# Will this change to a Trainium2 kernel pass its check?

The kernel runs 3 model parts in a row (tinystar, lstm, stablelm) on the 8 cores of one Trainium2 chip. It is written with Tile and Bass and kept as a source tree under src/, which a build step joins into one file. The check builds it, runs it in the instruction-level simulator with the race detector on, and compares the outputs with a reference. The source before the change passes.

## The change

~~~diff
--- a/src/common/order.py
+++ b/src/common/order.py
@@ -47,6 +47,9 @@
     def alone(self, c, lane, *tensors):
         self.hand(lane, *tensors)
         lane.mark(lane.engine.copy(c.spark[:], c.minus_half[:]) if lane is self.act else lane.engine.engine_nop())
+    def hold(self, lane, n, *tensors):
+        self.hands.append((lane, n, tensors))
+        self.sp.engine.keepalive_nop([self.sp.engine.lower_ap(t[:]) for t in tensors])
     def early(self, lane, *tensors):
         lane.engine.clobber_nop([lane.engine.lower_ap(t[:]) for t in tensors])
     def give(self, what, lane, n=None):
--- a/src/common/warm.py
+++ b/src/common/warm.py
@@ -5,4 +5,9 @@
     if n:
         s.pe.mark(last)
         s.done(s.pe, arena.pairs[bank // 2])
+def pace(s, arena, bank, lhs, rhs, n, cycles=240):
+    for _ in range(n):
+        s.pe.wait_self()
+        s.lanes.nc.tensor.nop(cycle_cnt=cycles)
+        warm(s, arena, bank, lhs, rhs, 1)
 
--- a/src/duet.py
+++ b/src/duet.py
@@ -1,7 +1,7 @@
 from src.common import norm
 from src.common.order import Section
 from src.common.types import Act
-from src.common.warm import warm
+from src.common.warm import pace
 from src.lstm import cell, project, start, steps
 from src.stablelm import attend, heads, load, output
 class Duet:
@@ -23,11 +23,13 @@
         self.drive(0, range(4), (1,))(s)
     def columns(self, s):
         load.columns(s, self.arena, self.c, self.sl, 4)
-    def warm(self, n):
+    def pace(self, n, bank=5):
         def piece(s):
-            warm(s, self.arena, 5, self.c.ident[:], self.ls.w_back[:, 0, :], n)
+            pace(s, self.arena, bank, self.c.ident[:], self.ls.w_back[:, 0, :], n)
             s.done(s.pe, self.c.ident)
         return piece
+    def stored(self, *tensors):
+        return lambda s: s.hold(s.dve, s.stated, *tensors)
     def own_inputs(self, s):
         project.own_columns(s, self.c, self.ls, s.dve)
     def own_rows(self, *steps):
@@ -43,8 +45,6 @@
                 project.rows(s, self.arena, self.c, self.ls, n, 7, s.dve)
             project.first_rows(s, self.arena, self.ls, n, 6)
         return piece
-    def turned(self, s):
-        heads.turned(s, self.arena, self.c, self.sl)
     def own_columns(self, s):
         load.own_input(s, self.c, self.sl, self.own)
     def qkv(self, part):
@@ -72,24 +72,25 @@
     def finished(self, half):
         return lambda s: self.decode.finish(s, half)
     def pieces(self):
-        low, high = (0, 1), (2, 3)
+        low, high, y0, y1 = (0, 1), (2, 3), list(self.outputs.y0.values()), self.outputs.y1
         return (
-            (self.second_drive, self.pump(3), self.drive(1, low), self.turn(6)),
-            (self.drive(1, high), self.own_inputs, self.columns, self.pump(2), self.first_rows(0), self.drive(2, low), self.turn(2), self.decode.prepare),
-            (self.first_rows(1), self.pump(2, behind=True), self.drive(2, high), self.turn(4)),
-            (self.turned, self.qkv(0), self.qkv(1), self.rotate),
-            (self.own_columns, self.pump(4), self.queries, self.drive(3, low + high), self.scores(0), self.rows(0), self.own_rows(2)),
-            (self.pump(4), self.scores(1), self.scores(2), self.rows(1), self.weigh(0), self.weigh(1), self.rows(2), self.spread(0), self.spread(1),
-             self.own_rows(3)),
-            (self.pump(2), self.scores(3), self.rows(3), self.weigh(2), self.weigh(3), self.mixed(0), self.spread(2), self.spread(3), self.own_rows(4)),
-            (self.qkv(2), self.mixed(1), self.taken(0), self.finished(0), self.own_rows(5, 6), self.mixed(2), self.mixed(3)),
+            (self.second_drive, self.pump(3), self.drive(1, (0,)), self.pace(1), self.drive(1, (1,)), self.pace(3), self.turn(6)),
+            (self.drive(1, high), self.own_inputs, self.pump(2), self.drive(2, low), self.first_rows(0), self.columns, self.pace(3), self.turn(2)),
+            (self.first_rows(1), self.pump(2, behind=True), self.drive(2, high), self.pace(5), self.decode.prepare, self.turn(4)),
+            (self.drive(3, low), self.pace(1), self.drive(3, high), self.own_rows(2), self.stored(*y0[:2])),
+            (self.own_columns, self.pump(2), self.qkv(0), self.qkv(1), self.rotate, self.own_rows(3), self.pace(1)),
+            (self.pump(4), self.qkv(2), self.queries, self.scores(0), self.rows(0), self.scores(1), self.pace(1, 3), self.stored(*y0[2:4])),
+            (self.pump(4), self.scores(2), self.own_rows(4), self.rows(1), self.weigh(0), self.scores(3), self.weigh(1), self.rows(2), self.rows(3), self.spread(0),
+             self.spread(1), self.mixed(0)),
+            (self.weigh(2), self.weigh(3), self.own_rows(5), self.mixed(1), self.taken(0), self.finished(0), self.spread(2),
+             self.spread(3), self.own_rows(6), self.mixed(2), self.mixed(3), self.stored(*y0[4:], *y1[:2])),
         )
     def sends(self):
         ls, sl, out = self.ls, self.sl, self.outputs
         first = lambda n, *rows: [lambda: self.exchange.to_first(*(out.rows(ls, i) for i in rows), kept=[out.tokens(ls, n)])]
         store = lambda *ns: [lambda: out.store_tokens(*ns)]
-        return (first(0), first(1), [lambda: self.exchange.gather(sl.x[:], ls.first[:])], first(2) + store(0, 1), first(3), first(4, 0) + store(2, 3),
-                first(5) + [lambda: out.store_rows(0)], store(4, 5))
+        return (first(0), first(1), [lambda: self.exchange.gather(sl.x[:], ls.first[:])], first(2) + store(0, 1), first(3, 0), first(4) + store(2, 3),
+                first(5, 1), store(4, 5) + [lambda i=i: out.store_rows(i) for i in range(2)])
     def run(self, outputs):
         self.outputs = outputs
         lanes, arena, c, ls, sl = self.lanes, self.arena, self.c, self.ls, self.sl
@@ -101,12 +102,12 @@
             self.keys.turn(s, 6)
         for n, (pieces, sends) in enumerate(zip(self.pieces(), self.sends())):
             steps.run(lanes, arena, c, ls, n, self.exchange, pieces, sends, self.rows_beside if n == 2 else None)
-            if n == 2:
+            if n == 3:
                 with Section(lanes, "statistics") as s:
                     heads.statistics(s, sl)
                 norm.power(lanes, c, sl, self.exchange.cc.last_trigger)
                 with Section(lanes, "centre") as s:
-                    heads.centre(s, sl)
+                    heads.turned(s, arena, c, sl, heads.centre(s, sl))
         with Section(lanes, "mix") as s:
             self.taken(1)(s)
             self.finished(1)(s)
@@ -115,11 +116,11 @@
             self.exchange.gather(sl.mixall[half][:].rearrange("p r u b -> p r (u b)"), sl.mixt[half][:].rearrange("p u b -> p (u b)"))
         output.run(lanes, arena, sl, 0)
         output.run(lanes, arena, sl, 1)
-        rows = [outputs.rows(ls, i) for i in (1, 2, 3)]
+        rows = [outputs.rows(ls, i) for i in (2, 3)]
         last = [(sl.y2all[half][part], sl.y2[half][part], lambda r, half=half, part=part: sl.y2all[half][part, r, :], range(8))
                 for half, part in enumerate((slice(0, 64), slice(64, 128)))]
-        self.exchange.to_first(*rows, *last, settle=ls.y0[:])
-        for i in (1, 2, 3):
+        self.exchange.to_first(rows[0], last[0], rows[1], last[1], settle=ls.y0[:])
+        for i in (2, 3):
             outputs.store_rows(i)
         for half in range(2):
             outputs.store_last(sl.y2all[half], half)
--- a/src/lstm/steps.py
+++ b/src/lstm/steps.py
@@ -24,8 +24,8 @@
         cell.advance(s, arena, p, i, t, add)
         s.give(p.w_back.name, s.pe)
         s.done(s.pe, p.w_back, state, arena.pairs[i % 2])
-        s.sp.wait(s.dve, s.dve.n)
-        lanes.nc.sync.nop()
+        s.stated = s.dve.n
+        s.sp.wait(s.dve, s.stated)
         for piece in pieces:
             piece(s)
     exchange.gather(p.state[n][:], p.send[t][:])
--- a/src/outputs.py
+++ b/src/outputs.py
@@ -26,5 +26,5 @@
             self.nc.sync.dma_start(out=rows, in_=self.y1[i][:, t, :].rearrange("(r b) n -> r b n", r=8), cond=self.pid < 1)
     def store_last(self, y2, half):
         rows = slice(half * 64, half * 64 + 64)
-        self.nc.sync.dma_start(out=self.outs[2][rows, :], in_=y2[rows].rearrange("b r n -> b (r n)"), cond=self.pid < 1)
+        self.nc.scalar.dma_start(out=self.outs[2][rows, :], in_=y2[rows].rearrange("b r n -> b (r n)"), cond=self.pid < 1)
 
--- a/src/schedule.py
+++ b/src/schedule.py
@@ -33,7 +33,7 @@
         for load in loads:
             load.over(slots[slot])
     return [*first, *second[:3], w_back, w_in, h0a, h0b, b_in, w_own, *second[3:], c0, *values[:2], *keys[:12], *w_q, *keys[12:15], *w_v, *w_k,
-            keys[15], *values[2:8], *values[10:12], *w_o, *values[8:10], *values[12:]]
+            keys[15], *values[2:12], *w_o, *values[12:]]
 def run(tc, ins, outs):
     nc = tc.nc
     arena, lanes = Arena(nc), Lanes(tc, DMAS)
--- a/src/stablelm/attend.py
+++ b/src/stablelm/attend.py
@@ -14,8 +14,10 @@
             lane.wait(other, n)
     def prepare(self, s):
         for t in (self.p.qx, *self.p.px):
-            s.dve.mark(self.nc.vector.memset(t[:], 0.0))
-        s.done(s.dve, self.p.qx, *self.p.px)
+            out = t[:].rearrange("p a b c -> p (a b c)").rearrange("p (a n) -> p a n", n=2 * P)
+            zero = self.c.ones[:].unsqueeze(1).to_broadcast([P, out.shape[1], 2 * P])
+            s.act.mark(self.nc.scalar.activation(out, zero, Act.Copy, scale=0.0))
+        s.done(s.act, self.p.qx, self.c.ones, *self.p.px)
     def scores(self, s, g):
         nc, p, bank = self.nc, self.p, SCORES[g]
         s.claim(s.pe, bank, ("gates", bank // 2))
--- a/src/stablelm/heads.py
+++ b/src/stablelm/heads.py
@@ -8,13 +8,12 @@
     norm.finish_stats(s, p, EPS, p.x, norm.beside(p.x[:]))
 def centre(s, p):
     out, x = p.xn[:].rearrange("p (r n) -> p r n", n=P), norm.features(p.x[:])
-    for h in range(2):
-        norm.centre(s, out[:, 4 * h:4 * h + 4], x[:, 4 * h:4 * h + 4], p)
+    ready = [norm.centre(s, out[:, 4 * h:4 * h + 4], x[:, 4 * h:4 * h + 4], p) for h in range(2)]
     s.done(s.dve, p.mv, p.rstd, p.xn, p.x)
-def turned(s, arena, c, p):
+    return max(ready)
+def turned(s, arena, c, p, ready):
     for h, lane in enumerate((s.dve, s.act)):
-        s.claim(s.pe, 6 + h)
-        n = moves.turn(s, c, arena.bank16(6 + h), [p.xn[:, k * P:(k + 1) * P] for k in TURNED[h]])
+        n = norm.turn(s, c, 6 + h, arena.bank16(6 + h), [p.xn[:, k * P:(k + 1) * P] for k in TURNED[h]], ready)
         lane.wait(s.pe, n)
         scaled(s, lane, arena, p, h)
     s.done(s.pe, p.xn, c.ident, arena.pairs[3])
~~~

## Review

The change adds a hold function to the section order, reorders pieces and moves statistics after step 3. What does a step run in src/lstm/steps.py around the changed wait?

~~~text
$ cat -n src/lstm/steps.py | sed -n '1,60p'
1	from src.common.order import Section
2	from src.common.warm import warm
3	from src.lstm import cell
4	from src.lstm.config import OUT
5	def run(lanes, arena, c, p, n, exchange, pieces, after, beside=None):
6	    i, t = divmod(n, 2)
7	    with Section(lanes, f"step{n}") as s:
8	        s.early(s.pe, arena.pairs[i % 2])
9	        s.early(s.act, p.gate, p.prod, arena.pairs[i % 2])
10	        s.early(s.dve, p.gate, p.prod, *p.cell, p.send[t])
11	        state = p.state[n - 1] if n else p.h0t
12	        if n == 0:
13	            for q in cell.ORDER:
14	                cell.back(s, arena, p, 0, 0, q, state)
15	            warm(s, arena, 4, c.ident[:], p.w_back[:, 0, :], 8)
16	            s.done(s.pe, c.ident)
17	        def add(q):
18	            if q == OUT and beside:
19	                beside(s)
20	            if n == 0:
21	                cell.drive(s, arena, c, p, 0, (q,), (0,))
22	                return s.pe.n
23	            return s.pe.mark(cell.back(s, arena, p, i, t, q, state))
24	        cell.advance(s, arena, p, i, t, add)
25	        s.give(p.w_back.name, s.pe)
26	        s.done(s.pe, p.w_back, state, arena.pairs[i % 2])
27	        s.sp.wait(s.dve, s.dve.n)
28	        lanes.nc.sync.nop()
29	        for piece in pieces:
30	            piece(s)
31	    exchange.gather(p.state[n][:], p.send[t][:])
32	    for piece in after:
33	        piece()
~~~

The steps file gates the sync lane at line 27 and adds a nop at line 28. What do the pieces of src/duet.py from line 80 on, the sends and run contain?

~~~text
$ cat -n src/duet.py | sed -n '80,127p'
80	            (self.turned, self.qkv(0), self.qkv(1), self.rotate),
81	            (self.own_columns, self.pump(4), self.queries, self.drive(3, low + high), self.scores(0), self.rows(0), self.own_rows(2)),
82	            (self.pump(4), self.scores(1), self.scores(2), self.rows(1), self.weigh(0), self.weigh(1), self.rows(2), self.spread(0), self.spread(1),
83	             self.own_rows(3)),
84	            (self.pump(2), self.scores(3), self.rows(3), self.weigh(2), self.weigh(3), self.mixed(0), self.spread(2), self.spread(3), self.own_rows(4)),
85	            (self.qkv(2), self.mixed(1), self.taken(0), self.finished(0), self.own_rows(5, 6), self.mixed(2), self.mixed(3)),
86	        )
87	    def sends(self):
88	        ls, sl, out = self.ls, self.sl, self.outputs
89	        first = lambda n, *rows: [lambda: self.exchange.to_first(*(out.rows(ls, i) for i in rows), kept=[out.tokens(ls, n)])]
90	        store = lambda *ns: [lambda: out.store_tokens(*ns)]
91	        return (first(0), first(1), [lambda: self.exchange.gather(sl.x[:], ls.first[:])], first(2) + store(0, 1), first(3), first(4, 0) + store(2, 3),
92	                first(5) + [lambda: out.store_rows(0)], store(4, 5))
93	    def run(self, outputs):
94	        self.outputs = outputs
95	        lanes, arena, c, ls, sl = self.lanes, self.arena, self.c, self.ls, self.sl
96	        start.send_inputs(ls, self.exchange)
97	        with Section(lanes, "start_state") as s:
98	            start.start_state(s, arena, c, ls)
99	            c.table(s, Act.Exp)
100	            load.small(s, self.ins, sl, self.vectors)
101	            self.keys.turn(s, 6)
102	        for n, (pieces, sends) in enumerate(zip(self.pieces(), self.sends())):
103	            steps.run(lanes, arena, c, ls, n, self.exchange, pieces, sends, self.rows_beside if n == 2 else None)
104	            if n == 2:
105	                with Section(lanes, "statistics") as s:
106	                    heads.statistics(s, sl)
107	                norm.power(lanes, c, sl, self.exchange.cc.last_trigger)
108	                with Section(lanes, "centre") as s:
109	                    heads.centre(s, sl)
110	        with Section(lanes, "mix") as s:
111	            self.taken(1)(s)
112	            self.finished(1)(s)
113	            self.own_rows(7)(s)
114	        for half in range(2):
115	            self.exchange.gather(sl.mixall[half][:].rearrange("p r u b -> p r (u b)"), sl.mixt[half][:].rearrange("p u b -> p (u b)"))
116	        output.run(lanes, arena, sl, 0)
117	        output.run(lanes, arena, sl, 1)
118	        rows = [outputs.rows(ls, i) for i in (1, 2, 3)]
119	        last = [(sl.y2all[half][part], sl.y2[half][part], lambda r, half=half, part=part: sl.y2all[half][part, r, :], range(8))
120	                for half, part in enumerate((slice(0, 64), slice(64, 128)))]
121	        self.exchange.to_first(*rows, *last, settle=ls.y0[:])
122	        for i in (1, 2, 3):
123	            outputs.store_rows(i)
124	        for half in range(2):
125	            outputs.store_last(sl.y2all[half], half)
~~~

The tables show drive(3) moves to step 3, and pace(1, 3) in step 5 aims at bank 3, so who owns bank 3 is a first hazard. How does src/lstm/cell.py order drive, back and advance on the gate banks?

~~~text
$ cat -n src/lstm/cell.py | sed -n '1,80p'
1	from src.common.types import P, Act, Alu
2	from src.lstm.config import CELL, FORGET, FT, IN, KT, OUT, SEQS
3	ORDER = (FORGET, IN, CELL, OUT)
4	def gate(arena, i, t, q):
5	    bank = t if q in (FORGET, CELL) else 1 - t
6	    return arena.bank(2 * (i % 2) + bank)[:, q * SEQS:(q + 1) * SEQS]
7	def fold(s, p):
8	    both = p.w_in[:, 0:2, :]
9	    s.dve.mark(s.lanes.nc.vector.tensor_tensor(both, both, p.w_in[:, FT:KT, :], Alu.add))
10	    s.hand(s.dve, p.w_in)
11	def drive(s, arena, c, p, i, quarters, steps=(0, 1)):
12	    nc = s.lanes.nc
13	    s.claim(s.pe, ("gates", i % 2))
14	    for q in quarters:
15	        for t in steps:
16	            out = gate(arena, i, t, q)
17	            for k in range(FT):
18	                nc.tensor.matmul(out, lhsT=p.w_in[:, k, q * P:(q + 1) * P], rhs=p.inputs(2 * i + t, k), start=i > 0 and q == IN and k == 0, stop=False,
19	                                 skip_group_check=True)
20	            last = nc.tensor.matmul(out, lhsT=p.b_in[:, q * P:(q + 1) * P], rhs=c.ones[:, 0:SEQS], start=False, stop=False, skip_group_check=True)
21	    s.pe.mark(last)
22	    s.done(s.pe, p.w_in, p.b_in, *(p.xt[min(2 * i + t, 1)] for t in steps), c.ones, arena.pairs[i % 2])
23	def back(s, arena, p, i, t, q, state):
24	    for k in range(KT):
25	        last = s.lanes.nc.tensor.matmul(gate(arena, i, t, q), lhsT=p.w_back[:, k, q * P:(q + 1) * P], rhs=state[:, k, :],
26	                                        start=i + t == 0 and q in (FORGET, IN) and k == 0, stop=k == KT - 1, skip_group_check=True)
27	    return last
28	def advance(s, arena, p, i, t, add):
29	    nc = s.lanes.nc
30	    old, new = p.cell[t], p.cell[1 - t]
31	    over = {CELL: FORGET, OUT: IN}
32	    read = {}
33	    for q in ORDER:
34	        if q in over:
35	            s.pe.wait(s.act, read[over[q]])
36	        s.act.wait(s.pe, add(q))
37	        read[q] = s.act.mark(nc.scalar.activation(p.gate[:, q, :], gate(arena, i, t, q), Act.Tanh, scale=1.0 if q == CELL else 0.5))
38	        if q == FORGET:
39	            s.dve.wait(s.act, read[q])
40	            s.dve.mark(nc.vector.scalar_tensor_tensor(p.prod[:, 1, :], p.gate[:, q, :], 1.0, old[:], Alu.add, Alu.mult))
41	        if q == CELL:
42	            s.dve.wait(s.act, read[q])
43	            s.dve.mark(nc.vector.scalar_tensor_tensor(p.prod[:, 0, :], p.gate[:, IN, :], 1.0, p.gate[:, q, :], Alu.add, Alu.mult))
44	            s.dve.wait_self()
45	            summed = s.dve.mark(nc.vector.tensor_tensor(p.prod[:, 1, :], p.prod[:, 0, :], p.prod[:, 1, :], Alu.add))
46	    s.give(("gates", i % 2), s.act)
47	    s.done(s.act, arena.pairs[i % 2])
48	    s.act.wait(s.dve, summed)
49	    n = s.act.mark(nc.scalar.activation(p.prod[:, 0, :], p.prod[:, 1, :], Act.Tanh, scale=0.5))
50	    s.dve.wait(s.act, read[OUT])
51	    s.dve.mark(nc.vector.tensor_scalar(p.gate[:, OUT, :], p.gate[:, OUT, :], 0.5, 0.5, Alu.mult, Alu.add))
52	    s.dve.wait_self()
53	    s.dve.mark(nc.vector.tensor_scalar(new[:], p.prod[:, 1, :], 0.5, None, Alu.mult))
54	    s.dve.wait(s.act, n)
55	    s.hand(s.act, p.gate, p.prod)
56	    s.dve.mark(nc.vector.tensor_tensor(p.send[t][:], p.gate[:, OUT, :], p.prod[:, 0, :], Alu.mult))
57	    s.hand(s.dve, p.send[t])
58	    s.hand(s.dve, p.gate, p.prod, *p.cell, skip=1)
~~~

Cell.py line 6 puts the gates of i=3 in banks 2 and 3, and drive fills them without any later refill. Which columns and flags does the warm matmul of bank 3 use in src/common/warm.py?

~~~text
$ cat -n src/common/warm.py | sed -n '1,12p'
1	def warm(s, arena, bank, lhs, rhs, n):
2	    s.claim(s.pe, bank)
3	    for _ in range(n):
4	        last = s.lanes.nc.tensor.matmul(arena.bank(bank), lhsT=lhs, rhs=rhs, start=True, stop=True)
5	    if n:
6	        s.pe.mark(last)
7	        s.done(s.pe, arena.pairs[bank // 2])
~~~

What are SEQS, the gate quarter numbers and the arena bank map?

~~~text
$ grep -rnE 'SEQS =|SEQS,|IN, |FORGET.*=|def bank|def bank16|pairs =|self\.pairs|class Arena|bank32' src
src/outputs.py:2:from src.lstm.config import SEQS, STEPS
src/outputs.py:9:        self.y1 = [nc.dram_tensor(f"y1all{i}", [SEQS, 2, 8 * P], BF16) for i in range(STEPS // 2)]
src/outputs.py:25:            rows = self.outs[1][first:first + SEQS, :].rearrange("(b r) n -> r b n", r=8)
src/tinystar/ffn.py:15:def bank(arena, h):
src/tinystar/ffn.py:73:    pairs = arena.pairs
src/common/arena.py:23:class Arena:
src/common/arena.py:28:        self.pairs = [nc.alloc_psum_tensor(f"banks{2 * i}{2 * i + 1}", [P, 1024], F32) for i in range(4)]
src/common/arena.py:34:    def bank(self, i, n=1):
src/common/arena.py:36:        return self.pairs[i // 2][:, first:first + 512 * n]
src/common/arena.py:37:    def bank16(self, i, n=1):
src/lstm/config.py:1:STEPS, SEQS, HID = 8, 96, 1024
src/lstm/config.py:5:IN, FORGET, CELL, OUT = range(4)
src/lstm/start.py:32:    n = s.pe.mark(nc.tensor.transpose(ps[:, 0:SEQS], p.c0[:], c.ident[0:SEQS, 0:SEQS]))
src/lstm/project.py:6:FIRST = (slice(0, SEQS), slice(SEQS, P))
src/lstm/project.py:13:    lane.mark(copy(p.natural[:].rearrange("p (b r) -> p r b", r=8), c.ident[0:SEQS, 0:SEQS].rearrange("p (r b) -> p r b", r=8)))
src/lstm/project.py:18:    ps = arena.bank(bank)[0:SEQS, 0:P]
src/lstm/cell.py:2:from src.lstm.config import CELL, FORGET, FT, IN, KT, OUT, SEQS
src/lstm/cell.py:3:ORDER = (FORGET, IN, CELL, OUT)
src/lstm/cell.py:26:                                        start=i + t == 0 and q in (FORGET, IN) and k == 0, stop=k == KT - 1, skip_group_check=True)
src/lstm/cell.py:43:            s.dve.mark(nc.vector.scalar_tensor_tensor(p.prod[:, 0, :], p.gate[:, IN, :], 1.0, p.gate[:, q, :], Alu.add, Alu.mult))
src/lstm/plan.py:3:from src.lstm.config import AHEAD, FT, HID, KT, PER, SEQS, STEPS
src/lstm/plan.py:22:        self.y1 = [act.take(f"ls_y1{i}", [SEQS, 2, P], BF16) for i in range(4)]
src/lstm/plan.py:27:        self.natural = const.take("ls_natural", [SEQS, SEQS], BF16)
src/lstm/plan.py:32:        self.h0 = [keys.take(f"ls_h0{i}", [SEQS, HID // 2], BF16) for i in range(2)]
src/lstm/plan.py:34:        self.c0 = late.take("ls_c0", [SEQS, P], BF16)
~~~

Bank ownership leads to the decode. Which banks and waits do the scores, rows, weigh and spread functions in src/stablelm/attend.py use?

~~~text
$ cat -n src/stablelm/attend.py | sed -n '1,80p'
1	from src.common import moves
2	from src.common.types import P, Act, Alu, Axis
3	from src.stablelm.config import CHUNK, E, HEADS, OWN, PARTS, PER, SCALE
4	from src.stablelm.heads import regroup
5	SCORES = MIX = (4, 5, 0, 1)
6	class Decode:
7	    def __init__(self, nc, arena, c, p):
8	        self.nc, self.arena, self.c, self.p = nc, arena, c, p
9	        self.counts = {}
10	    def note(self, s, lane, *key):
11	        self.counts.setdefault((s, *key), []).append((lane, lane.n))
12	    def follow(self, s, lane, *key):
13	        for other, n in self.counts.get((s, *key), ()):
14	            lane.wait(other, n)
15	    def prepare(self, s):
16	        for t in (self.p.qx, *self.p.px):
17	            s.dve.mark(self.nc.vector.memset(t[:], 0.0))
18	        s.done(s.dve, self.p.qx, *self.p.px)
19	    def scores(self, s, g):
20	        nc, p, bank = self.nc, self.p, SCORES[g]
21	        s.claim(s.pe, bank, ("gates", bank // 2))
22	        ps = self.arena.bank(bank)[:, 0:P].rearrange("p (h b) -> p h b", b=PER)
23	        for keys in p.keys[PARTS * g:PARTS * (g + 1)]:
24	            s.claim(s.pe, ("turned", keys.name))
25	        self.follow(s, s.pe, "queries")
26	        for b in range(g * PER, (g + 1) * PER):
27	            keys = p.keys[b // CHUNK]
28	            for t in range(2):
29	                last = nc.tensor.matmul(ps[:, :, b % PER], lhsT=keys[:, b % CHUNK, :, t], rhs=p.qx[:, t, :, b], start=b % PER + t == 0,
30	                                        stop=b % PER + t == PER, skip_group_check=True)
31	        s.pe.mark(last)
32	        self.note(s, s.pe, "scored", g)
33	        for keys in p.keys[PARTS * g:PARTS * (g + 1)]:
34	            s.give(keys.name, s.pe)
35	        s.done(s.pe, p.qx, self.arena.pairs[bank // 2], *p.keys[PARTS * g:PARTS * (g + 1)])
36	    def turned_scores(self, g):
37	        return self.arena.bank(SCORES[g])[:, P:2 * P]
38	    def rows(self, s, *groups):
39	        p, counts = self.p, []
40	        for g in groups:
41	            self.follow(s, s.act, "scored", g)
42	            counts.append(moves.copy(s, s.act, p.scores[:, g, :], self.arena.bank(SCORES[g])[:, 0:P]))
43	            s.done(s.act, p.scores, self.arena.pairs[SCORES[g] // 2])
44	        for g, n in zip(groups, counts):
45	            s.pe.wait(s.act, n)
46	            s.pe.mark(self.nc.tensor.transpose(self.turned_scores(g), p.scores[:, g, :], self.c.ident32[:]))
47	            self.note(s, s.pe, "rows", g)
48	            s.done(s.pe, p.scores, self.arena.pairs[SCORES[g] // 2], self.c.ident32)
49	    def weigh(self, s, g):
50	        nc, p, pair = self.nc, self.p, self.arena.pairs[SCORES[g] // 2]
51	        col = lambda i: p.stat[:, i, g:g + 1]
52	        self.follow(s, s.dve, "rows", g)
53	        s.dve.mark(nc.vector.reduce_max(col(1), self.turned_scores(g), axis=Axis.X))
54	        s.dve.wait_self()
55	        n = s.dve.mark(nc.vector.tensor_scalar(col(1), col(1), col(0), -SCALE, Alu.max, Alu.mult))
56	        s.act.wait(s.dve, n)
57	        s.act.mark(nc.scalar.activation(p.weights[:, g, :], self.turned_scores(g), Act.Exp, bias=col(1), scale=SCALE, accum_out=col(3)))
58	        s.act.mark(nc.scalar.activation(col(2), col(0), Act.Exp, bias=col(1), scale=SCALE))
59	        s.give(SCORES[g], s.act)
60	        self.note(s, s.act, "weighed", g)
61	        s.done(s.dve, p.stat, pair)
62	        s.done(s.act, p.stat, p.weights, pair)
63	    def spread(self, s, g):
64	        nc, p = self.nc, self.p
65	        col = lambda i: p.stat[:, i, g:g + 1]
66	        self.follow(s, s.dve, "weighed", g)
67	        s.dve.mark(nc.vector.tensor_tensor(col(4), col(3), col(2), Alu.add))
68	        s.dve.wait_self()
69	        s.dve.mark(nc.vector.reciprocal(col(4), col(4)))
70	        s.dve.wait_self()
71	        s.dve.mark(nc.vector.tensor_scalar(p.weights[:, g, :], p.weights[:, g, :], col(4), None, Alu.mult))
72	        s.dve.mark(nc.vector.tensor_tensor(col(5), col(2), col(4), Alu.mult))
73	        s.dve.wait_self()
74	        s.dve.mark(nc.vector.transpose(p.back[:, g, :], p.weights[:, g, :]))
75	        s.dve.wait_self()
76	        src = p.back[:, g, :].rearrange("p (r s b) -> p r s b", r=2, s=2)
77	        out = p.px[g][:].rearrange("p r (h s) b -> p h r s b", s=2)
78	        s.act.wait(s.dve, s.dve.n)
79	        for h in range(HEADS):
80	            rows = slice(h * PER, (h + 1) * PER)
~~~

Warm.py line 4 writes a full bank with start=True, arena.py line 36 makes a bank 512 columns, and SEQS is 96 with four quarters: bank 3 holds gates of i=3. Do any other lines of src call drive, back or gate?

~~~text
$ grep -rnE '\bdrive\(|second_drive|\bback\(|\bgate\(|warm\(|pairs\[1\]|bank\(3|bank\(2' src
src/duet.py:20:    def drive(self, i, quarters, step=(0, 1)):
src/duet.py:21:        return lambda s: cell.drive(s, self.arena, self.c, self.ls, i, quarters, step)
src/duet.py:22:    def second_drive(self, s):
src/duet.py:23:        self.drive(0, range(4), (1,))(s)
src/duet.py:26:    def warm(self, n):
src/duet.py:28:            warm(s, self.arena, 5, self.c.ident[:], self.ls.w_back[:, 0, :], n)
src/duet.py:77:            (self.second_drive, self.pump(3), self.drive(1, low), self.turn(6)),
src/duet.py:78:            (self.drive(1, high), self.own_inputs, self.columns, self.pump(2), self.first_rows(0), self.drive(2, low), self.turn(2), self.decode.prepare),
src/duet.py:79:            (self.first_rows(1), self.pump(2, behind=True), self.drive(2, high), self.turn(4)),
src/duet.py:81:            (self.own_columns, self.pump(4), self.queries, self.drive(3, low + high), self.scores(0), self.rows(0), self.own_rows(2)),
src/tinystar/start.py:40:        warm(s, arena, 0, c.ident[E:P, :], p.qt[E:P, 0, :], 8)
src/tinystar/project.py:79:        warm(s, arena, 5, c.ident[:], w[:, 0, 0:512], 10)
src/tinystar/ffn.py:16:    return arena.bank(2 + h)[:, 0:PARTS[h].stop - PARTS[h].start]
src/tinystar/ffn.py:23:    s.done(s.pe, arena.pairs[1])
src/tinystar/ffn.py:32:            s.done(s.dve, arena.pairs[1])
src/tinystar/ffn.py:35:            s.done(s.act, arena.pairs[1])
src/tinystar/ffn.py:39:            s.done(lane, arena.pairs[1])
src/tinystar/ffn.py:42:    awake = lambda n: warm(s, arena, 0, c.ident[:], rhs, n)
src/tinystar/ffn.py:87:        warm(s, arena, 0, c.ident[:], ups[0][:, 0, 0:512], 3)
src/tinystar/ffn.py:100:        warm(s, arena, 2, c.ident[:], ups[0][:, 0, 0:512], 3)
src/tinystar/ffn.py:111:        warm(s, arena, 0, c.ident[:], downs[1][:, 0, 0:512], 4)
src/tinystar/ffn.py:114:        s.done(s.pe, pairs[1])
src/tinystar/attend.py:57:        ps = self.arena.bank(3)[E:E + 1, :]
src/tinystar/attend.py:140:        warm(s, arena, 4, c.ident[:], p.qt[:, 0, :], 3)
src/tinystar/attend.py:159:                    warm(s, arena, bank, c.ident[:], p.kvall[l][:].rearrange("p r n -> p (r n)")[:, 0:512], 1)
src/tinystar/attend.py:172:        warm(s, arena, 0, c.ident[:], p.qt[:, 0, :], 3)
src/common/warm.py:1:def warm(s, arena, bank, lhs, rhs, n):
src/lstm/cell.py:4:def gate(arena, i, t, q):
src/lstm/cell.py:6:    return arena.bank(2 * (i % 2) + bank)[:, q * SEQS:(q + 1) * SEQS]
src/lstm/cell.py:11:def drive(s, arena, c, p, i, quarters, steps=(0, 1)):
src/lstm/cell.py:16:            out = gate(arena, i, t, q)
src/lstm/cell.py:23:def back(s, arena, p, i, t, q, state):
src/lstm/cell.py:25:        last = s.lanes.nc.tensor.matmul(gate(arena, i, t, q), lhsT=p.w_back[:, k, q * P:(q + 1) * P], rhs=state[:, k, :],
src/lstm/cell.py:37:        read[q] = s.act.mark(nc.scalar.activation(p.gate[:, q, :], gate(arena, i, t, q), Act.Tanh, scale=1.0 if q == CELL else 0.5))
src/lstm/steps.py:14:                cell.back(s, arena, p, 0, 0, q, state)
src/lstm/steps.py:15:            warm(s, arena, 4, c.ident[:], p.w_back[:, 0, :], 8)
src/lstm/steps.py:21:                cell.drive(s, arena, c, p, 0, (q,), (0,))
src/lstm/steps.py:23:            return s.pe.mark(cell.back(s, arena, p, i, t, q, state))
src/stablelm/output.py:8:        ps, pair = arena.bank(2 + 2 * half)[rows, 0:OWN], arena.pairs[1 + half]
src/stablelm/attend.py:122:        ps = self.arena.bank(2 + half)[rows, 0:OWN]
(42 lines in all)
~~~

Which columns does arena.bank(3) cover in src/common/arena.py?

~~~text
$ cat -n src/common/arena.py | sed -n '1,45p'
1	from src.common.types import BF16, F32, P, U8
2	KB = 1024
3	SIZES = {F32: 4, BF16: 2, U8: 1}
4	REGIONS = {
5	    "const": (0, 17 * KB),
6	    "act": (17 * KB, 47616),
7	    "ring": (17 * KB + 47616, 63 * KB),
8	    "raw": (80 * KB + 47616, 16 * KB),
9	    "keys": (96 * KB + 47616, 64 * KB + 128),
10	}
11	END = 160 * KB + 47616 + 128
12	class Region:
13	    def __init__(self, arena, name, start, size):
14	        self.arena, self.name, self.at, self.end = arena, name, start, start + size
15	    def take(self, name, shape, dtype):
16	        size = SIZES[dtype]
17	        for n in shape[1:]:
18	            size *= n
19	        at = self.at
20	        self.at += -(-size // 32) * 32
21	        assert self.at <= self.end, f"{name} ends {self.at - self.end} bytes behind region {self.name}"
22	        return self.arena.place(name, shape, dtype, at)
23	class Arena:
24	    def __init__(self, nc):
25	        self.nc = nc
26	        self.base = -(-nc.sbuf_base // 32) * 32
27	        self.slab = nc.alloc_sbuf_tensor("arena", [P, END + 32], U8)
28	        self.pairs = [nc.alloc_psum_tensor(f"banks{2 * i}{2 * i + 1}", [P, 1024], F32) for i in range(4)]
29	    def place(self, name, shape, dtype, at):
30	        return self.nc.alloc_sbuf_tensor_at(name, list(shape), dtype, offset=self.base + at)
31	    def region(self, name, skip=0):
32	        start, size = REGIONS[name]
33	        return Region(self, name, start + skip, size - skip)
34	    def bank(self, i, n=1):
35	        first = i % 2 * 512
36	        return self.pairs[i // 2][:, first:first + 512 * n]
37	    def bank16(self, i, n=1):
38	        return self.bank(i, n).bitcast(BF16)
~~~

Does centre in src/common/norm.py return a count, and what are the arguments and waits of norm.turn, given the moved statistics?

~~~text
$ cat -n src/common/norm.py | sed -n '1,80p'
1	from contextlib import nullcontext
2	from src.common import moves
3	from src.common.types import BF16, Act, Alu
4	STATS = 6
5	def features(t):
6	    n = 2 * (t.shape[-1] - STATS)
7	    wide = t.bitcast(BF16)
8	    return wide[:, 0:n] if len(t.shape) == 2 else wide[:, :, 0:n]
9	def beside(t):
10	    n = t.shape[-1] - STATS
11	    return t[:, n:] if len(t.shape) == 2 else t[:, :, n:]
12	def stats(s, chunks, p, eps):
13	    for i, x in enumerate(chunks):
14	        s.dve.mark(s.lanes.nc.vector.bn_stats(p.st[:, i, :], x))
15	    finish_stats(s, p, eps, p.st)
16	def finish_stats(s, p, eps, t, view=None):
17	    nc = s.lanes.nc
18	    s.dve.wait_self()
19	    s.dve.mark(nc.vector.bn_aggr(p.mv[:], t[:] if view is None else view))
20	    s.dve.wait_self()
21	    s.dve.mark(nc.vector.tensor_scalar(p.rstd[:], p.mv[:, 1:2], eps, None, Alu.add))
22	    s.hand(s.dve, p.rstd, t, p.mv)
23	def power(lanes, c, p, send=None):
24	    with lanes.tc.issue_after(send.ins) if send is not None else nullcontext():
25	        lanes.nc.gpsimd.tensor_tensor(p.rstd[:], p.rstd[:], c.minus_half[:], Alu.pow)
26	def centre(s, out, x, p):
27	    return s.dve.mark(s.lanes.nc.vector.tensor_scalar(out, x, p.mv[:, 0:1], p.rstd[:, 0:1], Alu.subtract, Alu.mult))
28	def turn(s, c, bank, ps, tiles, ready):
29	    s.claim(s.pe, bank)
30	    s.pe.wait(s.dve, ready)
31	    return moves.turn(s, c, ps, tiles)
32	def scale(s, lane, out, ps, gain, bias):
33	    nc = s.lanes.nc
34	    if lane is s.dve:
35	        return lane.mark(nc.vector.tensor_scalar(out, ps, gain, bias, Alu.mult, Alu.add))
36	    return lane.mark(nc.scalar.activation(out, ps, Act.Identity, bias=bias, scale=gain))
~~~

Norm.py lines 26 to 31 show that centre returns a count and that turn claims and waits, so that helper is closed. How does src/stablelm/plan.py place px and qx, which prepare fills?

~~~text
$ cat -n src/stablelm/plan.py | sed -n '1,70p'
1	from src.common.types import BF16, F32, P
2	from src.common.norm import STATS
3	from src.stablelm.config import BATCH, CHUNK, GROUPS, HALF, HEADS, KT, OWN, PER, ROT, RUN
4	KB = 1024
5	VALUES = (("ring", 45 * KB), ("ring", 18 * KB), ("ring", 27 * KB), ("ring", 36 * KB), ("raw", 0), ("ring", 0), ("keys", 0), ("keys", 8 * KB))
6	class Plan:
7	    def __init__(self, arena):
8	        const = arena.region("const", skip=14 * KB + 512)
9	        self.rows = const.take("sl_rows", [2 * KT, P], BF16)
10	        self.vec = const.take("sl_vec", [P, 2 * KT], F32)
11	        self.bias = const.take("sl_bias", [P, 3 * OWN], BF16)
12	        self.cs16 = const.take("sl_cs16", [P, 4, ROT], BF16)
13	        self.cs = const.take("sl_cs", [P, 4, ROT], F32)
14	        self.stack = const.take("sl_stack", [P, OWN // HEADS], BF16)
15	        self.place = const.take("sl_place", [P, PER], F32)
16	        self.quarter = const.take("sl_quarter", [P, GROUPS], F32)
17	        self.w = [arena.region("ring", skip=skip * KB).take(f"sl_w{n}", [P, KT, OWN], BF16) for n, skip in (("q", 0), ("k", 9), ("v", 54))]
18	        self.w_o = arena.region("ring", skip=9 * KB).take("sl_w_o", [P, KT, OWN], BF16)
19	        keys = arena.region("keys")
20	        self.keys = [keys.take(f"sl_k{i}", [P, CHUNK, P, 2], BF16) for i in range(BATCH // CHUNK)]
21	        keys = arena.region("keys", skip=P)
22	        self.raw = [keys.take(f"sl_raw{i}", [P, CHUNK, RUN], BF16) for i in range(BATCH // CHUNK)]
23	        places = [(name, skip + at) for name, skip in VALUES for at in (0, 4 * KB)]
24	        self.values = [arena.region(name, skip=skip).take(f"sl_v{i}", [P, CHUNK, RUN], BF16) for i, (name, skip) in enumerate(places)]
25	        early = arena.region("act")
26	        self.x = early.take("sl_x", [P, 8, P // 2 + STATS], F32)
27	        self.xown = early.take("sl_xown", [P, OWN], BF16)
28	        self.mv = early.take("sl_mv", [P, 2], F32)
29	        self.rstd = early.take("sl_rstd", [P, 1], F32)
30	        self.stat = early.take("sl_stat", [P, 8, GROUPS], F32)
31	        self.ht = arena.region("act", skip=26112).take("sl_ht", [P, KT, P], BF16)
32	        early = arena.region("act", skip=26112 + 4 * KB)
33	        self.qkv = early.take("sl_qkv", [P, 3 * OWN], F32)
34	        self.rot = early.take("sl_rot", [P, 2, 8 * 2 * ROT], F32)
35	        self.qd = early.take("sl_qd", [P, OWN], BF16)
36	        self.qx = early.take("sl_qx", [P, 2, HEADS, BATCH], BF16)
37	        assert early.at <= arena.region("act", skip=36 * KB).at
38	        late = arena.region("act", skip=8 * KB)
39	        self.y2all = [late.take(f"sl_y2all{i}", [P, 8, OWN], BF16) for i in range(2)]
40	        self.xn = arena.region("act", skip=43904).take("sl_xn", [P, HALF], BF16)
41	        dead = arena.region("const", skip=2 * KB)
42	        self.scores = dead.take("sl_scores", [P, GROUPS, P], F32)
43	        self.back = dead.take("sl_back", [P, GROUPS, P], BF16)
44	        self.weights = dead.take("sl_weights", [P, GROUPS, P], BF16)
45	        self.px = [dead.take(f"sl_px{g}", [P, 2, 8, PER], BF16) for g in range(GROUPS)]
46	        self.conv = dead.take("sl_conv", [P, 2, P], F32)
47	        assert dead.at <= arena.region("const", skip=11 * KB).at
48	        late = arena.region("act", skip=16 * KB)
49	        self.m1 = late.take("sl_m1", [P, HEADS, P], BF16)
50	        self.mix32 = late.take("sl_mix32", [P, OWN], F32)
51	        self.mixb = late.take("sl_mixb", [P, OWN], BF16)
52	        self.mixt = [late.take(f"sl_mixt{i}", [P, 2, P // 2], BF16) for i in range(2)]
53	        self.y2 = [late.take(f"sl_y2{i}", [P, OWN], BF16) for i in range(2)]
54	        late = arena.region("act", skip=3 * KB)
55	        self.mixall = [late.take(f"sl_mixall{i}", [P, 8, 2, P // 2], BF16) for i in range(2)]
~~~

The reads show no drive refilling bank 3. What shape has c.ones, which prepare broadcasts?

~~~text
$ grep -rnE 'self\.ones|ones =|BATCH|AHEAD =|^P\b|P, |PER =' src/common/consts.py
3:from src.common.types import BF16, F32, P, Act, Alu
8:        self.ident = region.take("ident", [P, P], BF16)
9:        self.ones = region.take("ones", [P, 2 * P], BF16)
10:        self.core = region.take("core_col", [P, 1], F32)
11:        self.minus_half = region.take("minus_half", [P, 1], F32)
12:        ident32 = self.ident32 = region.take("ident32", [P, P], F32)
13:        self.count = count = region.take("count8", [P, 8], F32)
15:        self.spark = region.take("spark", [P, 1], F32)
23:            s.dve.mark(nc.vector.memset(self.ones[:], 1.0))
32:            s.done(s.dve, self.ident, self.ones, self.minus_half, ident32, *rows)
~~~

What values have BATCH, PER, HEADS and GROUPS, for the shapes of qx and px?

~~~text
$ grep -rnE = src/stablelm/config.py
1:BATCH, D, HEADS, E, PAST = 128, 2048, 4, 64, 128
2:HALF = D // 2
3:KT = D // 128
4:OWN = HEADS * E
5:RUN = 4 * E
6:GROUPS, PER = 4, 32
7:CHUNK = 8
8:PARTS = PER // CHUNK
9:ROT = 8
10:EPS = 1e-6
11:SCALE = 0.125
~~~

The last results showed that c.ones is [P, 2P], matching the broadcast in prepare. What does the check report for the changed kernel?

## Verdict

1. The change moves drive(3) from step 4 to step 3, adds pace, moves centre, stores and prepare, and adds hold.
2. cell.py line 6 places the gates of i=3 in banks 2 and 3 (2 * (3 % 2) + 0 or 1). The claim at line 13 meets the credit of line 46, so the earlier drive itself waits for the tanh reads of step 3.
3. Step 5 now runs pace(1, 3). Warm.py line 4 writes arena.bank(3) with start=True; arena.py lines 35 and 36 make that 512 columns, and the gates use 4 * 96 = 384 of them. The input sums of i=3 that lie in bank 3 are therefore replaced by identity times w_back.
4. In steps 6 and 7, back (cell.py lines 24 to 26) accumulates with start=False, since i+t is not 0. Nothing drives i=3 again. Both writers are on the PE, so no race is likely and the memory is written.
5. Before the change no piece wrote bank 3 between drive(3) in step 4 and step 6.
6. Closed: norm.centre returns a count and norm.turn waits on it (norm.py lines 26 to 31); prepare's shapes divide by 256 (qx 1024, px 512 elements) and ones has 256 columns.
7. Open: the keepalive with its dve count in hold, and the tile orders between sections for moved loads, stores and scores, because the scheduler was not read. They weigh less than step 3. The gates of steps 6 and 7 come out wrong.

Forecast: wrong values.

## The check

~~~text
tile_stack_tinystar_lstm_stablelm.py: 35 modules, 1747 lines
Relative error of output 0 in the simulator: 4.566e-03
Relative error of output 1 in the simulator: 1.085e-01
Relative error of output 2 in the simulator: 5.971e-03
E   AssertionError: relative error 1.084754e-01 > 2e-2 in output 1
E   assert 0.10847539119069609 < 0.02
1 failed
~~~

## Finding the cause

The run gives output 1 a relative error of 1.085e-01 against a limit of 2e-2; outputs 0 and 2 lie below it. Does heads.spread, the queries piece ahead of pace(1, 3), use bank 7 or another bank of pairs[3]?

~~~text
$ cat -n src/stablelm/heads.py | sed -n '76,115p'
76	    s.done(s.dve, p.conv, p.place, p.stat)
77	    return k
78	def spread(s, arena, c, p, decode):
79	    ps = arena.bank16(6)[:, 0:2 * P]
80	    s.claim(s.pe, 6)
81	    n = moves.turn(s, c, ps, [p.qd[:, t::2] for t in range(2)])
82	    for h, lane in enumerate((s.dve, s.act, s.dve, s.act)):
83	        rows = slice(h * PER, (h + 1) * PER)
84	        src = ps[rows].rearrange("p (t b) -> p t b", b=BATCH)
85	        s.give(6, lane, moves.copy_after(s, lane, p.qx[rows, :, h, :], src, (s.pe, n)))
86	        decode.note(s, lane, "queries")
87	        s.done(lane, p.qx, arena.pairs[3])
88	    s.claim(s.pe, 7)
89	    s.give(7, s.dve, regroup(s, p, arena.bank(7), p.stat[:, 7, :], p.stat[:, 0, :], 0))
90	    s.done(s.pe, p.qd, c.ident, arena.pairs[3])
~~~

Which pieces stand around pace(1, 3) in the changed src/duet.py, and which of them name a bank of pairs[3]?

~~~text
$ cat -n src/duet.py | sed -n '73,94p'
73	        return lambda s: self.decode.finish(s, half)
74	    def pieces(self):
75	        low, high, y0, y1 = (0, 1), (2, 3), list(self.outputs.y0.values()), self.outputs.y1
76	        return (
77	            (self.second_drive, self.pump(3), self.drive(1, (0,)), self.pace(1), self.drive(1, (1,)), self.pace(3), self.turn(6)),
78	            (self.drive(1, high), self.own_inputs, self.pump(2), self.drive(2, low), self.first_rows(0), self.columns, self.pace(3), self.turn(2)),
79	            (self.first_rows(1), self.pump(2, behind=True), self.drive(2, high), self.pace(5), self.decode.prepare, self.turn(4)),
80	            (self.drive(3, low), self.pace(1), self.drive(3, high), self.own_rows(2), self.stored(*y0[:2])),
81	            (self.own_columns, self.pump(2), self.qkv(0), self.qkv(1), self.rotate, self.own_rows(3), self.pace(1)),
82	            (self.pump(4), self.qkv(2), self.queries, self.scores(0), self.rows(0), self.scores(1), self.pace(1, 3), self.stored(*y0[2:4])),
83	            (self.pump(4), self.scores(2), self.own_rows(4), self.rows(1), self.weigh(0), self.scores(3), self.weigh(1), self.rows(2), self.rows(3), self.spread(0),
84	             self.spread(1), self.mixed(0)),
85	            (self.weigh(2), self.weigh(3), self.own_rows(5), self.mixed(1), self.taken(0), self.finished(0), self.spread(2),
86	             self.spread(3), self.own_rows(6), self.mixed(2), self.mixed(3), self.stored(*y0[4:], *y1[:2])),
87	        )
88	    def sends(self):
89	        ls, sl, out = self.ls, self.sl, self.outputs
90	        first = lambda n, *rows: [lambda: self.exchange.to_first(*(out.rows(ls, i) for i in rows), kept=[out.tokens(ls, n)])]
91	        store = lambda *ns: [lambda: out.store_tokens(*ns)]
92	        return (first(0), first(1), [lambda: self.exchange.gather(sl.x[:], ls.first[:])], first(2) + store(0, 1), first(3, 0), first(4) + store(2, 3),
93	                first(5, 1), store(4, 5) + [lambda i=i: out.store_rows(i) for i in range(2)])
94	    def run(self, outputs):
~~~

The reads showed bank 7 used by regroup in the queries piece, with its credit given by the DVE at heads.py line 89, and that no other piece of step 5 after it names pairs[3]. Does the check pass with the pace matmul in bank 7?

The message names output 1, the LSTM rows, with relative error 1.085e-01 against 2e-2. Duet.py line 80 finishes drive(3) in step 3, and cell.py line 6 puts those input sums in banks 2 and 3. The change then set pace(1, 3) in step 5 (duet.py line 82). Its warm matmul (warm.py line 4, start=True) overwrites bank 3, and so the IN and OUT sums of step 6 and the FORGET and CELL sums of step 7. In those steps back (cell.py lines 24 to 26) adds onto the remains with start=False. Bank 7 holds no live sums then: regroup in queries is its last user, and heads.py line 89 gives the credit that warm claims at warm.py line 2.

~~~diff
--- a/src/duet.py
+++ b/src/duet.py
@@ -79,7 +79,7 @@
             (self.first_rows(1), self.pump(2, behind=True), self.drive(2, high), self.pace(5), self.decode.prepare, self.turn(4)),
             (self.drive(3, low), self.pace(1), self.drive(3, high), self.own_rows(2), self.stored(*y0[:2])),
             (self.own_columns, self.pump(2), self.qkv(0), self.qkv(1), self.rotate, self.own_rows(3), self.pace(1)),
-            (self.pump(4), self.qkv(2), self.queries, self.scores(0), self.rows(0), self.scores(1), self.pace(1, 3), self.stored(*y0[2:4])),
+            (self.pump(4), self.qkv(2), self.queries, self.scores(0), self.rows(0), self.scores(1), self.pace(1, 7), self.stored(*y0[2:4])),
             (self.pump(4), self.scores(2), self.own_rows(4), self.rows(1), self.weigh(0), self.scores(3), self.weigh(1), self.rows(2), self.rows(3), self.spread(0),
              self.spread(1), self.mixed(0)),
             (self.weigh(2), self.weigh(3), self.own_rows(5), self.mixed(1), self.taken(0), self.finished(0), self.spread(2),
~~~

The kernel likely passes: output 1 falls below 2e-2 and likely near the errors of outputs 0 and 2, since the input sums of steps 6 and 7 stay whole in banks 2 and 3. Outputs 0 and 2 likely keep their errors. The remaining risk is an order on bank 7.

~~~text
tile_stack_tinystar_lstm_stablelm.py: 35 modules, 1747 lines
Relative error of output 0 in the simulator: 4.566e-03
Relative error of output 1 in the simulator: 4.888e-03
Relative error of output 2 in the simulator: 5.971e-03
1 passed
~~~

## Why

In the changed src/duet.py, drive(3) leaves the input sums of i=3 in banks 2 and 3 (src/lstm/cell.py, line 6) during step 3. In step 5, pace(1, 3) calls warm, whose matmul (src/common/warm.py, line 4) writes the 512 columns of bank 3 with start=True. Step 6 for IN and OUT and step 7 for FORGET and CELL then add the recurrent part with start=False onto what is left there. The check reported output 1 at 1.085e-01 against a limit of 2e-2. With only the bank argument changed from 3 to 7, output 1 fell to 4.888e-03 and the check passed; outputs 0 and 2 were unchanged.

To carry away: in these runs the LSTM rows failed when a warm matmul wrote a bank holding driven input sums still to be used, and held when no warm matmul wrote such a bank.

Read before the verdict: src/lstm/steps.py:1-60, src/duet.py:80-127, src/lstm/cell.py:1-80, src/common/warm.py:1-12, src/stablelm/attend.py:1-80, src/common/arena.py:1-45, src/common/norm.py:1-80, src/stablelm/plan.py:1-70.
